# Will this change to a Trainium2 kernel pass its check?

The kernel runs 3 model parts in a row (gemma, jetmoe, whisper) on the 8 cores of one Trainium2 chip. It is written with Tile and Bass and kept as a source tree under src/, which a build step joins into one file. The check builds it, runs it in the instruction-level simulator with the race detector on, and compares the outputs with a reference. The source before the change passes.

## The change

~~~diff
--- /dev/null
+++ b/src/common/pipeline.py
@@ -0,0 +1,42 @@
+from src.common.kernel import ALU
+from src.common.order import mm
+def held(tiles):
+    return [getattr(t, "tile", t) for t in tiles]
+class Semaphores:
+    def __init__(self, tc, name, sets):
+        self.sets = [[tc.alloc_semaphore(f"{name}{n}{part}") for part in ("a", "b", "act", "out")] for n in range(sets)]
+        self.turns = 0
+    def next(self):
+        n, use = self.turns % len(self.sets), self.turns // len(self.sets) + 1
+        self.turns += 1
+        return (*self.sets[n], use)
+def group(k, out, pairs, sem):
+    pairs = list(pairs)
+    for n, (lhsT, rhs) in enumerate(pairs):
+        last = k.nc.tensor.matmul(out, lhsT, rhs, start=n == 0, stop=n == len(pairs) - 1)
+    last.then_inc(sem, 1)
+    return len(pairs)
+def gated(k, sems, gate, up, func, act, out, tiles):
+    nc = k.nc
+    a, b, acted, done, use = sems.next()
+    with k.tc.tile_critical(name="gated", done={(done, 1): held(tiles)}):
+        n = group(k, *gate, a) + group(k, *up, b)
+        nc.scalar.wait_ge(a, use)
+        nc.scalar.activation(act, gate[0], func).then_inc(acted, 1)
+        nc.vector.wait_ge(acted, use)
+        nc.vector.wait_ge(b, use)
+        nc.vector.tensor_tensor(out, act, up[0], ALU.mult).then_inc(done, 1)
+    yield mm(n, gate[0].shape[-1])
+def copied(k, sems, ps, pairs, out, tiles):
+    nc = k.nc
+    a, _, _, done, use = sems.next()
+    with k.tc.tile_critical(name="copied", done={(done, 1): held(tiles)}):
+        n = group(k, ps, pairs, a)
+        if sems.turns % 2:
+            nc.scalar.wait_ge(a, use)
+            nc.scalar.copy(out, ps).then_inc(done, 1)
+        else:
+            nc.vector.wait_ge(a, use)
+            nc.vector.tensor_copy(out, ps).then_inc(done, 1)
+    yield mm(n, ps.shape[-1])
+
--- a/src/common/stream.py
+++ b/src/common/stream.py
@@ -1,41 +1,58 @@
 from src.common.arena import width
 SEMAPHORES = 12
 PACKET = 13000
+class Place:
+    def __init__(self, name, shape, dtype, sources):
+        self.name, self.shape, self.dtype, self.sources = name, shape, dtype, sources
+        self.tile, self.span, self.released = None, None, False
+    def __getitem__(self, index):
+        assert self.tile is not None, f"{self.name} is used before the ring has room for it"
+        return self.tile[index]
 class Stream:
     def __init__(self, tc, arena, span):
         self.tc, self.nc, self.arena = tc, tc.nc, arena
         self.base, self.size = arena.spans[span]
         self.cursor, self.turn = 0, 0
+        self.waiting, self.live = [], []
         self.sems = [tc.alloc_semaphore(f"stream{n}") for n in range(SEMAPHORES)]
     def room(self, name, shape, dtype):
-        t = self._next(name, shape, dtype)
-        self.nc.vector.memset(t[0:1, 0, 0:1], 0.0)
-        return t
-    def _take(self, shape, dtype):
-        need = width(dtype)
-        for n in shape[1:]:
-            need *= n
-        need = (need + 63) // 64 * 64
-        if self.cursor + need > self.size:
-            self.cursor = 0
-        self.cursor += need
-        return self.base + self.cursor - need
-    def _next(self, name, shape, dtype):
-        return self.arena.raw(name, shape, dtype, self._take(shape, dtype))
+        return self.load(name, shape, dtype)
     def load(self, name, shape, dtype, *sources):
-        t = self._next(name, shape, dtype)
+        place = Place(name, shape, dtype, sources)
+        self.waiting.append(place)
+        return place
+    def release(self, *places):
+        for p in places:
+            p.released = True
+        self.live = [p for p in self.live if not p.released]
+        self.go_on()
+    def go_on(self):
+        while self.waiting:
+            place = self.waiting[0]
+            need = width(place.dtype)
+            for n in place.shape[1:]:
+                need *= n
+            need = (need + 63) // 64 * 64
+            at = self.cursor if self.cursor + need <= self.size else 0
+            if any(at < p.span[1] and p.span[0] < at + need for p in self.live):
+                return
+            self.cursor = at + need
+            place.span = (at, at + need)
+            place.tile = self.arena.raw(place.name, place.shape, place.dtype, self.base + at)
+            self.live.append(self.waiting.pop(0))
+            if place.sources:
+                self._start(place)
+    def _start(self, place):
+        t, done, n = place.tile, {}, 0
         sem = self.sems[self.turn % len(self.sems)]
         self.turn += 1
-        done = {}
         with self.tc.tile_critical(name="stream", done=done):
-            n = 0
-            for s in sources:
-                out, in_ = (s[0](t), s[1]) if isinstance(s, tuple) else (t[: shape[0]], s)
-                for a, b in self._pieces(in_, dtype):
+            for s in place.sources:
+                out, in_ = (s[0](t), s[1]) if isinstance(s, tuple) else (t[: place.shape[0]], s)
+                for a, b in self._pieces(in_, place.dtype):
                     self.nc.sync.dma_start(out=out[:, a:b], in_=in_[:, a:b]).then_inc(sem, 16)
                     n += 1
             done[(sem, 16 * n)] = [t]
-        return t
     @staticmethod
     def _pieces(source, dtype):
         rows = source.shape[1]
--- a/src/gemma/ffn.py
+++ b/src/gemma/ffn.py
@@ -1,15 +1,18 @@
 from src.common.arena import BF16, F32
-from src.common.kernel import ACT, ALU
-from src.common.order import mm
+from src.common.kernel import ACT
+from src.common.pipeline import copied, gated
 from src.common.rows import moving
 from src.gemma.config import D, FT, KT, TOK
 CHUNK = 384
-def to_rows(k, innerT, weight, i, send, columns):
+def to_rows(k, sems, innerT, weight, i, send, columns, last=False):
     for n in range(columns.start, columns.stop, CHUNK):
         ps = k.acc([128, CHUNK])
         blocks = [weight(f, n) for f in range(innerT.shape[1])]
-        yield from k.steps(ps[:], ((innerT[:, f, i * 128 : (i + 1) * 128], w) for f, w in enumerate(blocks)), CHUNK, 9)
-        k.evac(send[:, n - columns.start : n - columns.start + CHUNK], ps[:])
+        pairs = [(innerT[:, f, i * 128 : (i + 1) * 128], w) for f, (w, _) in enumerate(blocks)]
+        tiles = [innerT, ps, send, blocks[0][1]]
+        yield from copied(k, sems, ps[:], pairs, send[:, n - columns.start : n - columns.start + CHUNK], tiles)
+        if last:
+            k.stream.release(blocks[0][1])
 def load_hidden(k):
     blocks = []
     for b in range(3):
@@ -22,19 +25,14 @@
 def load_down(k):
     src = k.ins["gemma_w_down"].rearrange("(f p) d -> p f d", p=128)
     blocks = [k.stream.load("g_down", [128, FT, CHUNK], BF16, src[:, :, n : n + CHUNK]) for n in range(0, D, CHUNK)]
-    return lambda f, n: blocks[n // CHUNK][:, f, :]
-def hidden(k, hT, blocks, fs, tiles, hid):
-    nc, n = k.nc, 128 * len(tiles)
+    return lambda f, n: (blocks[n // CHUNK][:, f, :], blocks[n // CHUNK])
+def hidden(k, sems, hT, blocks, fs, tiles, hid):
+    n = 128 * len(tiles)
     at = slice(tiles.start * 128, tiles.stop * 128)
     for f in fs:
         b, j = divmod(f, 3)
-        cut = slice(j * 128, j * 128 + 128)
-        banks = []
-        for w in blocks[b]:
-            ps = k.acc([128, TOK])
-            yield from k.steps(ps[:, 0:n], ((w[:, kt, cut], moving(hT, kt, tiles)) for kt in range(KT)), n)
-            banks.append(ps)
+        g, u = k.acc([128, TOK]), k.acc([128, TOK])
+        product = [(ps[:, 0:n], [(w[:, kt, j * 128 : j * 128 + 128], moving(hT, kt, tiles)) for kt in range(KT)]) for ps, w in zip((g, u), blocks[b])]
         t = k.place("g_gelu", [128, TOK], F32, at=2048 * (f % 2))
-        nc.scalar.activation(t[:, 0:n], banks[0][:, 0:n], ACT.Gelu_apprx_tanh)
-        nc.vector.tensor_tensor(hid[:, f, at], t[:, 0:n], banks[1][:, 0:n], ALU.mult)
+        yield from gated(k, sems, *product, ACT.Gelu_apprx_tanh, t[:, 0:n], hid[:, f, at], [hT, *blocks[b], g, u, t, hid])
 
--- a/src/gemma/layer.py
+++ b/src/gemma/layer.py
@@ -1,5 +1,6 @@
 from src.common.arena import BF16
 from src.common.order import Event
+from src.common.pipeline import Semaphores
 from src.gemma import attention, ffn, front, qkv, stages
 from src.gemma.config import BLOCKS, D, FT, KT, TT
 SCATTERED, GATHERED = 8000, 6000
@@ -14,6 +15,7 @@
         self.send = [k.place("send", [128, D], BF16, at=4608 * (i % 2)) for i in range(8)]
         self.recv = [k.place("recv", [128, D], BF16, at=4608 * (i % 4)) for i in range(8)]
         self.hT = k.place("g_hT", [128, TT, 8, 288], BF16)
+        self.copies = Semaphores(k.tc, "copy", 3)
         self.ready = [Event() for _ in range(TT)]
         self.done = [Event() for _ in range(TT)]
     def load(self):
@@ -44,12 +46,13 @@
         def rows_out(i):
             attention.mix(k, p[i], self.v, f.rs, i, self.mixT)
             yield 1000
-            yield from ffn.to_rows(k, self.mixT, lambda f, n: self.wo[:, f, n : n + ffn.CHUNK], i, self.send[i], range(D))
+            yield from ffn.to_rows(k, self.copies, self.mixT, lambda f, n: (self.wo[:, f, n : n + ffn.CHUNK], self.wo), i, self.send[i], range(D))
             landed = round1.scatter(self.recv[i][:], self.send[i][:])
             k.line.spawn(self.middle(i, landed, round1), rank=1, delay=SCATTERED)
         for i in (0, 1):
             f.squares(i)
             yield from f.transpose(i, self.cols)
+            k.stream.release(f.x[i])
         f.scales(0)
         for i in (0, 1):
             yield from qkv.values(k, self.wv, f.xT[0], i, self.v)
@@ -58,21 +61,25 @@
         for i in (2, 3):
             f.squares(i)
             yield from f.transpose(i, self.cols)
+            k.stream.release(f.x[i])
         p.update(attention.weights(k, self.qT, self.kT, self.mask, (0, 1)))
         yield 600
         for i in (2, 3):
             yield from qkv.values(k, self.wv, f.xT[1], i, self.v)
+        k.stream.release(self.wv)
         f.scales(1)
         yield from rows_out(0)
         yield from rows_out(1)
         yield from qkv.fill(k, self.tabs, f.rs, 1)
         yield from group(1)
+        k.stream.release(self.wk, self.wq, *f.xT)
         yield from meanwhile(range(0, 4))
         p.update(attention.weights(k, self.qT, self.kT, self.mask, (2, 3)))
         yield 1200
         yield from meanwhile(range(4, 10))
         yield from rows_out(2)
         yield from rows_out(3)
+        k.stream.release(self.wo)
     def middle(self, i, landed, round1):
         k = self.k
         landed()
@@ -83,17 +90,18 @@
         arrivals[0]()
         k.line.fire(self.ready[i], 0)
     def inner(self):
-        args = (self.k, self.hT, self.blocks)
+        args = (self.k, self.k.gates, self.hT, self.blocks)
         yield self.ready[1]
         yield from ffn.hidden(*args, range(0, 3), range(0, 2), self.hid)
         yield self.ready[3]
-        yield from ffn.hidden(*args, range(0, 3), range(2, 4), self.hid)
-        yield from ffn.hidden(*args, range(3, FT), range(0, 4), self.hid)
+        for b in range(FT // 3):
+            yield from ffn.hidden(*args, range(3 * b, 3 * b + 3), range(0 if b else 2, 4), self.hid)
+            self.k.stream.release(*self.blocks[b])
     def outer(self, round2, after, last):
         k = self.k
         for i in range(TT):
             send, recv = self.send[4 + i], self.recv[4 + i]
-            yield from ffn.to_rows(k, self.hid, self.down, i, send, range(D))
+            yield from ffn.to_rows(k, self.copies, self.hid, self.down, i, send, range(D), i == TT - 1)
             landed = round2.scatter(recv[:], send[:])
             if i == TT - 1:
                 last()
--- a/src/jetmoe/experts.py
+++ b/src/jetmoe/experts.py
@@ -1,6 +1,7 @@
 from src.common.arena import BF16, F32
-from src.common.kernel import ACT, ALU
+from src.common.kernel import ACT
 from src.common.order import mm
+from src.common.pipeline import gated
 from src.jetmoe.config import BLOCK, CAP, D, FT, INNER, KT, SLOT_TILES
 def load(k):
     gate_up, down = [], []
@@ -15,16 +16,14 @@
         down.append(k.stream.load("m_down", [128, FT, w], BF16, src))
     return [gate_up[n : n + 2] for n in range(0, len(gate_up), 2)], down
 def hidden(k, hgT, blocks, hid, fs):
-    nc = k.nc
     for f in fs:
         b, at = divmod(f, 3)
         ps = k.acc([128, 2, CAP])
-        for n, w in enumerate(blocks[b]):
-            k.matmuls(ps[:, n, :], ((w[:, kt, at * 128 : at * 128 + 128], hgT[:, kt, :]) for kt in range(KT)))
+        product = [(ps[:, n, :], [(w[:, kt, at * 128 : at * 128 + 128], hgT[:, kt, :]) for kt in range(KT)]) for n, w in enumerate(blocks[b])]
         t = k.place("m_act", [128, CAP], F32, at=640 * (f % 2))
-        nc.scalar.activation(t[:], ps[:, 0, :], ACT.Silu)
-        nc.vector.tensor_tensor(hid[:, f, :], t[:], ps[:, 1, :], ALU.mult)
-        yield mm(2 * KT, CAP)
+        yield from gated(k, k.gates, *product, ACT.Silu, t[:], hid[:, f, :], [hgT, *blocks[b], ps, t, hid])
+        if at == 2 or f == FT - 1:
+            k.stream.release(*blocks[b])
 def shrink(k, hid, down, yT, y):
     nc = k.nc
     for n in range(KT):
@@ -33,6 +32,8 @@
         k.matmuls(ps[:], ((down[b][:, f, at * 128 : at * 128 + 128], hid[:, f, :]) for f in range(FT)))
         k.evac(yT[:, n, :], ps[:])
         yield mm(FT, CAP)
+        if at == 2 or n == KT - 1:
+            k.stream.release(down[b])
         if n % 4 == 1 and n > 4:
             yield from rows(k, yT, y, n - 5)
     yield 0, 400
--- a/src/jetmoe/layer.py
+++ b/src/jetmoe/layer.py
@@ -55,6 +55,7 @@
             if hs is not None:
                 yield from shared.back(k, hs, i - 1, self.hsT)
             hs = yield from shared.product(k, turned[i], i, self.w, self.slots)
+        k.stream.release(self.w)
         k.line.fire(self.shared, 0)
         yield 0, 1000
         yield from shared.back(k, hs, TT - 1, self.hsT)
--- a/src/schedule.py
+++ b/src/schedule.py
@@ -3,6 +3,7 @@
 from src.common.arena import BF16
 from src.common.kernel import ACT, Kernel
 from src.common.order import Event, Timeline
+from src.common.pipeline import Semaphores
 from src.gemma.config import WIDTH
 from src.gemma.layer import Gemma
 from src.jetmoe.gates import Slots
@@ -15,27 +16,29 @@
     with ExitStack() as stack:
         k = Kernel(tc, stack, sbuf_map(), ins, outs)
         k.line = Timeline()
+        k.gates = Semaphores(tc, "gate", 2)
         gemma, whisper = Gemma(k), Whisper(k)
         gemma.load_vectors()
         gemma.load()
         whisper.memory.load()
+        gemma.load_ffn()
+        moe = JetMoe(k, gemma)
+        moe.load()
+        whisper.load()
+        k.stream.go_on()
         gemma.rows.load()
         slots = Slots(k)
         whisper.load_vectors()
-        gemma.load_ffn()
+        landing = [Landing(k, f"y{n}") for n in range(2)]
         zero = k.place("c_zero", [128, WIDTH], BF16)
         k.nc.vector.memset(zero[:], 0.0)
-        landing = [Landing(k, f"y{n}") for n in range(2)]
-        for one in landing:
-            one.clear(zero)
-        moe = JetMoe(k, gemma)
-        moe.load()
-        whisper.load()
         rounds = k.exchange
         def main():
             gemma.prepare()
             yield from gemma.attend(rounds.open([*gemma.recv[0:4], gemma.hT], 8), whisper.memory.turn)
             yield from whisper.remember(gemma.cols[:, 54:57])
+            for one in landing:
+                one.clear(zero)
             k.line.spawn(slots.make(k), rank=4)
             moe.slots = slots
             whisper.prepare()
@@ -47,15 +50,15 @@
             yield from moe.main(lambda: rounds.open([*moe.recv, whisper.h_all[0]], 5))
             k.preload(ACT.Sqrt)
             yield moe.finished[0]
-            yield from whisper.main(rounds.current, moe.y1[0:64, 0, :], last_round, opened, crossing)
+            yield from whisper.main(rounds.current, moe.y1[0:64, 0, :], last_round, opened, collect)
         opened = Event()
         def last_round():
             yield moe.finished[3]
             rounds.open([*whisper.buffers, *(one.rows for one in landing)], SENDS + 2)
             k.line.fire(opened, 0)
-        def crossing():
-            for n, rows in enumerate((gemma.rows.y0, moe.y1)):
-                k.line.spawn(landing[n].collect(rounds.current, rows, outs[n]), rank=4, delay=6000 * n)
+            collect(0)
+        def collect(n):
+            k.line.spawn(landing[n].collect(rounds.current, (gemma.rows.y0, moe.y1)[n], outs[n]), rank=4)
         k.line.spawn(main(), rank=5)
         with tc.manual_schedule(engines={E.PE, E.Pool, E.Activation, E.DVE}):
             k.line.run()
--- a/src/whisper/layer.py
+++ b/src/whisper/layer.py
@@ -46,7 +46,7 @@
         ps = steps.summed(k, self.recv[n], columns)
         k.nc.vector.tensor_tensor(new, ps, new, ALU.add)
         yield 1500
-    def main(self, exchange, y1, last_round, opened, crossing):
+    def main(self, exchange, y1, last_round, opened, collect):
         k, c = self.k, self.cols
         nc = k.nc
         mask = selfattn.mask(k)
@@ -63,11 +63,11 @@
         part = steps.product(k, selfattn.pairs(k, k.mixT, self.wo), 640)
         yield from self.scattered(exchange, 0, part, 640, xs[0], self.bias["b_o"], xs[1])
         yield from self.gathered(exchange, 1, xs[1], st[1], c["g_c"], c["b_c"], ACT.Exp)
-        crossing()
         yield from cross.attend(k, k.hT, self.wcq, c, self.memory.kT, self.memory.v, exchange, self.every)
         part = steps.product(k, selfattn.pairs(k, k.mixT, self.wco), D)
         yield from self.scattered(exchange, 1, part, D, xs[1], self.bias["b_co"], xs[2])
         yield from self.gathered(exchange, 2, xs[2], st[2], c["g_m"], c["b_m"], ACT.Gelu_apprx_tanh)
+        collect(1)
         hid = ffn.hidden(k, k.hT, self.up, c["b_up"])
         part = steps.product(k, ffn.pairs(hid, self.down), D)
         yield from self.scattered(exchange, 2, part, D, xs[2], self.bias["b_down"], xs[3])
--- a/src/whisper/memory.py
+++ b/src/whisper/memory.py
@@ -22,6 +22,8 @@
                 k.nc.tensor.transpose(ps[:, j, :], self.mem[:, j, kt * 128 : kt * 128 + 128], k.consts.ident[:])
             k.evac(self.memT[:, kt, :], ps[:].rearrange("p j t -> p (j t)"))
             yield mm(RT, 128)
+        if tiles.stop == KT:
+            k.stream.release(self.mem)
     def keys(self, bias):
         k = self.k
         for m, (at, n) in enumerate(TILES):
@@ -30,6 +32,7 @@
                 k.matmuls(ps[0:n, :], ((self.w[0][:, kt, at : at + n], self.memT[:, kt, c : c + 384]) for kt in range(KT)))
                 k.nc.vector.tensor_scalar(self.kT[0:n, m, c : c + 384], ps[0:n, :], bias[0:n, m : m + 1], None, ALU.add)
                 yield mm(KT, 384)
+        k.stream.release(self.w[0])
     def values(self):
         k = self.k
         for f in range(RT):
@@ -37,4 +40,5 @@
             k.matmuls(ps[:], ((self.memT[:, kt, f * 128 : f * 128 + 128], self.w[1][:, kt, :]) for kt in range(KT)))
             k.nc.vector.tensor_tensor(self.v[:, f, :], ps[:], self.bias[:], ALU.add)
             yield mm(KT, MINE)
+        k.stream.release(self.w[1], self.memT)
 
~~~

## Review

Nothing has been printed yet beyond the change, which makes Stream's ring place a tile only once there is room for it and adds manual semaphores in tile_critical blocks. How does src/common/kernel.py allocate accumulators, place tiles, evacuate PSUM and order its matmuls?

~~~text
$ cat -n src/common/kernel.py | sed -n '1,56p'
1	import concourse.bass as bass
2	from concourse import mybir
3	from src.common.arena import Arena, F32
4	from src.common.consts import Consts
5	from src.common.exchange import Exchange
6	from src.common.order import mm
7	from src.common.stream import Stream
8	ACT = mybir.ActivationFunctionType
9	ALU = mybir.AluOpType
10	class Kernel:
11	    X = mybir.AxisListType.X
12	    ds = staticmethod(bass.ds)
13	    float32 = F32
14	    def __init__(self, tc, stack, spans, ins, outs):
15	        self.tc, self.nc, self.ins, self.outs = tc, tc.nc, ins, outs
16	        self.arena = Arena(tc, stack, spans)
17	        self.stream = Stream(tc, self.arena, "ring")
18	        self.exchange = Exchange(tc)
19	        self.consts = Consts(tc.nc, self.arena)
20	        self.pool_id = tc.nc.gpsimd.partition_id()
21	        self.flip = 0
22	    def place(self, name, shape, dtype, at=0):
23	        return self.arena.place(name, shape, dtype, at)
24	    def acc(self, shape, dtype=F32, ring=(0, 1, 2, 3)):
25	        return self.arena.bank(ring, shape, dtype)
26	    def fold(self, shape):
27	        return self.arena.bank((4,) if self.line.idle else (4, 5), shape, F32)
28	    def tr(self, shape, dtype=mybir.dt.bfloat16, ring=(6, 7)):
29	        return self.arena.bank(ring, shape, dtype)
30	    def evac(self, out, in_):
31	        self.flip += 1
32	        if self.flip % 2:
33	            self.nc.scalar.copy(out, in_)
34	        else:
35	            self.nc.vector.tensor_copy(out, in_)
36	    def matmuls(self, out, pairs):
37	        pairs = list(pairs)
38	        for n, (lhsT, rhs) in enumerate(pairs):
39	            self.nc.tensor.matmul(out, lhsT, rhs, start=n == 0, stop=n == len(pairs) - 1)
40	    def preload(self, func):
41	        t = self.place("c_table", [128, 1], F32)
42	        self.nc.scalar.activation(t[0:1, :], self.consts.row[0:1, 3:4], func)
43	    def keep_warm(self, bank):
44	        columns = 240
45	        out = self.arena.bank((bank,), [128, columns], F32)
46	        def idle(ns):
47	            for _ in range(int(0.7 * ns / mm(1, columns))):
48	                self.nc.tensor.matmul(out[:], self.consts.ident[:], self.consts.fold[:], start=True, stop=True)
49	        self.line.idle = idle
50	    def steps(self, out, pairs, columns, every=6):
51	        pairs = list(pairs)
52	        for n, (lhsT, rhs) in enumerate(pairs):
53	            self.nc.tensor.matmul(out, lhsT, rhs, start=n == 0, stop=n == len(pairs) - 1)
54	            if n % every == every - 1 and n < len(pairs) - 1:
55	                yield mm(every, columns)
56	        yield mm((len(pairs) - 1) % every + 1, columns)
~~~

How does src/common/arena.py, which kernel.py imports, give out raw tiles and placed tiles, and does it track which bytes are shared by two tiles?

~~~text
$ cat -n src/common/arena.py | sed -n '1,35p'
1	import concourse.bass as bass
2	from concourse import mybir
3	F32 = mybir.dt.float32
4	BF16 = mybir.dt.bfloat16
5	I32 = mybir.dt.int32
6	KB = 1024
7	SBUF_BYTES = 206 * KB
8	BANK = 2 * KB
9	def width(dtype):
10	    return 2 if dtype == BF16 else 4
11	class Arena:
12	    def __init__(self, tc, stack, spans):
13	        self.tc, self.spans = tc, spans
14	        self.pool = stack.enter_context(tc.tile_pool(name="arena", bufs=1))
15	        self.banks = stack.enter_context(tc.tile_pool(name="banks", bufs=1, space=bass.MemoryType.PSUM))
16	        self.turn = {}
17	        self.count = 0
18	    def place(self, name, shape, dtype, at=0):
19	        offset, size = self.spans[name]
20	        need = width(dtype)
21	        for n in shape[1:]:
22	            need *= n
23	        assert at + need <= size, f"{name}: {at} + {need} > {size}"
24	        assert offset + size <= SBUF_BYTES, f"{name} ends at {offset + size}"
25	        return self.raw(name, shape, dtype, offset + at)
26	    def raw(self, name, shape, dtype, offset):
27	        self.count += 1
28	        full = [128, *shape[1:]]
29	        t = self.pool.tile(full, dtype, name=f"{name}_{self.count}", offset=offset)
30	        return t
31	    def bank(self, ring, shape, dtype=F32):
32	        i = self.turn.get(ring, 0)
33	        self.turn[ring] = i + 1
34	        self.count += 1
35	        return self.banks.tile([128, *shape[1:]], dtype, name=f"ps{self.count}", offset=ring[i % len(ring)] * BANK)
~~~

Line 29 of src/common/arena.py passes explicit offsets to pool.tile; the arena lines do not show overlap tracking. Which pages of docs/ explain tile_critical and done?

~~~text
$ grep -rnE 'tile_critical|done=|done\b.*semaphore' docs
(library or docs, not printed)
~~~

The hits point to docs/trainium-docs/programming-models/02-tile.md, lines 86 to 160, for raw bodies and done. How do values count across sections?

~~~text
$ cat -n docs/trainium-docs/programming-models/02-tile.md | sed -n '78,157p'
(library or docs, not printed)
~~~

The page says that Tile adds no waits between the instructions of a body, that with done= it still orders an instruction of the body after earlier work on whichever tensors that instruction touches, and that a listed semaphore's count at entry is added to the body's own wait_ge; pipeline.py lists only the fourth semaphore of a set. Hazards: PE reaching a set's next increment before its ACT or DVE wait (2 gate or 3 copy sets against a 4-bank ring), body accesses left unordered, moved collects. What does docs/ say about semaphore races and the race detector?

~~~text
$ grep -rnE '[Ss]emaphore race|race detector|[Rr]ace-detect|detect_race|race_detect' docs
(library or docs, not printed)
~~~

The hits point to docs/trainium-docs/memories/02-psum.md lines 189 and 206, where unordered accesses of two engines to one PSUM bank and quadrant count as a conflict whatever their bytes. In gated() the ACT waits for semaphore a while PE continues with the up group. What exactly does that page make illegal?

~~~text
$ cat -n docs/trainium-docs/memories/02-psum.md | sed -n '174,226p'
(library or docs, not printed)
~~~

The page answers that any unordered pair of engines on one bank and quadrant conflicts. The change's pipeline.py gives ACT only a wait on semaphore a, and experts.hidden allocates one accumulator for both products. What are CAP and the other sizes in src/jetmoe/config.py, so that the span of ps within its bank can be worked out?

~~~text
$ cat -n src/jetmoe/config.py | sed -n '1,25p'
1	from src.gemma.config import BLOCKS, PARTS, WIDTH
2	D = 2048
3	KT = D // 128
4	TT = 4
5	INNER = 2816
6	FT = INNER // 128
7	SHARED = 176
8	TOKENS = 512
9	CAP = 160
10	REST = CAP - 128
11	BOTH = REST + SHARED - 128
12	BLOCK = 384
13	SLOT_TILES = ((0, 128), (128, REST))
14	EPS = 1e-5
15	CUTS = [(PARTS, 0, 128), (PARTS - 16, 128, WIDTH)]
16	ALL8 = ("core_a", "core_b", "hbm")
17	SPEC = {
18	    "jetmoe_w_gate": (ALL8, None, None),
19	    "jetmoe_w_up": (ALL8, None, None),
20	    "jetmoe_w_down": (ALL8, None, None),
21	    "jetmoe_w_sg": (None, ALL8),
22	    "jetmoe_w_su": (None, ALL8),
23	    "jetmoe_w_sd": (ALL8, None),
24	    "jetmoe_gates": (None, ALL8),
25	}
~~~

CAP 160 puts both products (2*160*4 = 1280 bytes) in one 2048-byte bank. Old hidden() left ps to Tile; now ACT reads ps[:, 0, :] with PE free to write ps[:, 1, :] in the same bank. The moved collects are still open. In src/schedule.py, when do remember, inner and outer start?

~~~text
$ cat -n src/schedule.py | sed -n '1,63p'
1	from contextlib import ExitStack
2	from concourse import mybir
3	from src.common.arena import BF16
4	from src.common.kernel import ACT, Kernel
5	from src.common.order import Event, Timeline
6	from src.gemma.config import WIDTH
7	from src.gemma.layer import Gemma
8	from src.jetmoe.gates import Slots
9	from src.jetmoe.layer import JetMoe
10	from src.outputs import Landing
11	from src.plan import sbuf_map
12	from src.whisper.layer import SENDS, Whisper
13	E = mybir.EngineType
14	def run(tc, ins, outs):
15	    with ExitStack() as stack:
16	        k = Kernel(tc, stack, sbuf_map(), ins, outs)
17	        k.line = Timeline()
18	        gemma, whisper = Gemma(k), Whisper(k)
19	        gemma.load_vectors()
20	        gemma.load()
21	        whisper.memory.load()
22	        gemma.rows.load()
23	        slots = Slots(k)
24	        whisper.load_vectors()
25	        gemma.load_ffn()
26	        zero = k.place("c_zero", [128, WIDTH], BF16)
27	        k.nc.vector.memset(zero[:], 0.0)
28	        landing = [Landing(k, f"y{n}") for n in range(2)]
29	        for one in landing:
30	            one.clear(zero)
31	        moe = JetMoe(k, gemma)
32	        moe.load()
33	        whisper.load()
34	        rounds = k.exchange
35	        def main():
36	            gemma.prepare()
37	            yield from gemma.attend(rounds.open([*gemma.recv[0:4], gemma.hT], 8), whisper.memory.turn)
38	            yield from whisper.remember(gemma.cols[:, 54:57])
39	            k.line.spawn(slots.make(k), rank=4)
40	            moe.slots = slots
41	            whisper.prepare()
42	            yield from gemma.inner()
43	            second = rounds.open([*gemma.recv[4:8], moe.h_all], 8)
44	            k.line.spawn(moe.share(), rank=4)
45	            yield from gemma.outer(second, moe.take_over(second), moe.hush)
46	            k.keep_warm(5)
47	            yield from moe.main(lambda: rounds.open([*moe.recv, whisper.h_all[0]], 5))
48	            k.preload(ACT.Sqrt)
49	            yield moe.finished[0]
50	            yield from whisper.main(rounds.current, moe.y1[0:64, 0, :], last_round, opened, crossing)
51	        opened = Event()
52	        def last_round():
53	            yield moe.finished[3]
54	            rounds.open([*whisper.buffers, *(one.rows for one in landing)], SENDS + 2)
55	            k.line.fire(opened, 0)
56	        def crossing():
57	            for n, rows in enumerate((gemma.rows.y0, moe.y1)):
58	                k.line.spawn(landing[n].collect(rounds.current, rows, outs[n]), rank=4, delay=6000 * n)
59	        k.line.spawn(main(), rank=5)
60	        with tc.manual_schedule(engines={E.PE, E.Pool, E.Activation, E.DVE}):
61	            k.line.run()
62	            rounds.close()
63	        print(f"PE timeline: {k.line.now / 1e3:.0f} us, waiting {k.line.stalls / 1e3:.0f} us")
~~~

The moved clear and collect concern Landing and the exchange. In src/outputs.py, where does Landing place its rows, and what do clear and collect write, send and wait for?

~~~text
$ cat -n src/outputs.py | sed -n '1,21p'
1	from src.common.arena import BF16
2	from src.gemma.config import BLOCKS, D, PARTS, WIDTH
3	class Landing:
4	    def __init__(self, k, name):
5	        self.k = k
6	        self.rows = k.nc.dram_tensor(name, [512, D], BF16)
7	    def clear(self, zero):
8	        wide = zero[:].unsqueeze(1).broadcast_to([128, BLOCKS, WIDTH])
9	        for i in range(4):
10	            at = self.rows[i * 128 : (i + 1) * 128, :].rearrange("p (b n) -> p b n", b=BLOCKS)
11	            self.k.nc.sync.dma_start(out=at, in_=wide)
12	    def place_of(self, rank):
13	        return self.rows[:, :].rearrange("(i r a) (b n) -> r b a i n", r=8, a=16, b=BLOCKS)[rank]
14	    def collect(self, exchange, mine, out):
15	        k = self.k
16	        own = self.place_of(0)
17	        for b in range(BLOCKS):
18	            k.nc.sync.dma_start(out=own[b], in_=mine[b * 16 : b * 16 + 16])
19	        exchange.to_first(self.place_of, mine[0:PARTS], self.rows[:, :])
20	        k.nc.sync.dma_start(out=out[:, :], in_=self.rows[:, 0 : out.shape[1]])
21	        yield 0
~~~

The order of sends and the counts of a round decide the moved collect. In src/common/exchange.py, which semaphores does a round use, who waits on them, and does the order of scatter, gather and collect matter to a count?

~~~text
$ cat -n src/common/exchange.py | sed -n '1,45p'
1	from concourse import mybir
2	from concourse.replica_groups import get_cc_xor_peer_info
3	Pool = mybir.EngineType.Pool
4	ALL = [list(range(8))]
5	SCATTER = "R (S a) d -> S (R a) d"
6	GATHER = "R p f -> S p R f"
7	GATHER_ROWS = "R (b a) n -> S (R a) (b n)"
8	class Round:
9	    def __init__(self, tc, cc):
10	        self.tc, self.cc, self.free = tc, cc, list(cc.sems)
11	    def _send(self, out, in_, **pattern):
12	        sem = self.free.pop(0)
13	        n = self.cc.remote_dma_broadcast_einops(out, in_, remote_sem=sem, **pattern)
14	        return lambda: self.cc.wait_inc(sem, n, acquire=[out])
15	    def scatter(self, recv, send):
16	        return self._send(recv, send, rearrange=SCATTER, sizes={"S": 8})
17	    def gather(self, every, mine):
18	        return self._send(every, mine, repeat=GATHER)
19	    def gather_rows(self, every, mine, blocks):
20	        return self._send(every, mine, repeat=GATHER_ROWS, sizes={"b": blocks})
21	    def to_first(self, place_of, mine, whole):
22	        sem = self.free.pop(0)
23	        for arm in self.tc.SwitchCoreId([Pool]):
24	            rank = arm.logical % 8
25	            peers = {r: get_cc_xor_peer_info(arm.logical, rank ^ r, node_id_4=arm.node_id_4) for r in range(8) if r != rank}
26	            if rank:
27	                to = peers[0]
28	                self.cc.remote_dma(
29	                    place_of(rank), mine, remote_sem=sem, pid=to.peer_pid, routing_id=to.peer_routing_id, dma_engine_mask=to.peer_dma_mask)
30	            else:
31	                self.cc.wait_entry_barrier(synchronizes=[whole])
32	                self.cc.wait_inc(sem, sum(p.peer_dma_mask.bit_count() for p in peers.values()), acquire=[whole])
33	class Exchange:
34	    def __init__(self, tc):
35	        self.tc, self.context = tc, None
36	    def open(self, outs, sends):
37	        self.close()
38	        self.context = self.tc.collective(replica_groups=ALL, shared_outs=[t[:, :] if len(t.shape) == 2 else t[:] for t in outs], sems=sends)
39	        self.current = Round(self.tc, self.context.__enter__())
40	        return self.current
41	    def close(self):
42	        if self.context:
43	            assert not self.current.free, f"{len(self.current.free)} sends of the round are missing"
44	            self.context.__exit__(None, None, None)
45	            self.context = None
~~~

Schedule lines 37 to 45 run attend, remember, inner, outer in sequence; collect(0), at rank 4, now precedes main's scatter, so to_first in a SwitchCoreId arm likely becomes the round's first send. What does lib/concourse/tile.py say of the entry barrier for a first send in an arm?

~~~text
$ grep -rnE 'entry.barrier|first send' lib/concourse/tile.py
(library or docs, not printed)
~~~

The hits point to lib/concourse/tile.py line 1416, which defines _entry_barrier_wait_once, and to line 2572, part of an assertion message for a switch on the partition id of which only some arms wait. Do lines 1416 to 1470 let each arm of a first Switch wait for itself?

~~~text
$ cat -n lib/concourse/tile.py | sed -n '1416,1475p'
(library or docs, not printed)
~~~

Lines 1416 to 1429 return the barrier wait for the collective's first operation in each basic block, so each arm likely carries its own; that likely settles the moved first send. The bank hazard in the expert's hidden() likely fires, and the reuse of semaphore a by PE stays open.

## Verdict

1. The change puts matmuls and their readers into tile_critical bodies with own semaphores, makes the ring place tiles once there is room (go_on(), which release() also calls), and moves Landing's clears and collects.
2. PSUM: before, the expert's hidden() was ordinary code that left ps to Tile. Tile adds no waits between the instructions of a body. gated() lets ACT start at semaphore a, which follows the gate group, while PE writes the up group; only DVE waits for b. Gemma gives g and u separate banks. JetMoe keeps one ps of 2*160*4 = 1280 bytes in a 2048-byte bank (arena.py lines 8 and 35). ACT reads ps[:, 0, :] while PE writes ps[:, 1, :], and nothing orders them. 02-psum.md line 206 calls this a conflict whatever the bytes.
3. Collect: sends pop semaphores in trace order; schedule.py and exchange.py show the same order on each core, and by tile.py lines 1416 to 1429, which give the barrier wait to the first operation in each basic block, each arm likely gets its own.
4. Open: PE may raise a set's a again before an older wait (3 copy sets, 4 banks). PE increments in order, so the older wait is likely still sound.
5. The bank conflict weighs most and likely fires: data race.

Forecast: data race.

## The check

~~~text
tile_stack_gemma_jetmoe_whisper.py: 36 modules, 1631 lines
E   concourse.bass_interp.WorkerRaceCondition: Worker process crashed during simulation: 1 (exit code 1), 2 (exit code 1), 3 (exit code 1), 4 (exit code 1), 5 (exit code 1), 6 (exit code 1), 7 (exit code 1), 8 (exit code 1)
E   Worker 1 raised bass_rust.PsumBankConflict: PSUM bank conflict (core 0): Activation READ(ps420_3157) and the earlier PE WRITE(ps420_3157) both use PSUM bank 0, partitions 0-31, and nothing orders them: the earlier instruction is PE instruction #2423 and engine Activation is only synchronized with PE instructions through #2420. Two engines may not access one 2048-byte PSUM bank within the same 32-partition quadrant at the same time, reads included and whether or not their bytes overlap (here partitions 0-127 on PE and 0-127 on Activation): the bank is one single-ported RAM per partition and the hardware does not arbitrate. On trn2 the NEFF runs to completion and NRT reports TRAINIUM_NC_ERROR_TYPE_PSUM_COLLISION (NRT_EXEC_COMPLETED_WITH_ERR, code 1004), a colliding read can return corrupted data and a colliding Activation or DVE write is mostly dropped; measured for every pairing of a PE write, an Activation read or write and a DVE read or write in one block, clean across quadrants and across banks. Order the two with a semaphore wait, or put them on different banks. (neuron-cc's s
E   Prior Instruction I-3179 :  PE Matmult out=[dt.float32@ps420_3157_set+160:[[320, 128], [1, 160]]] in=[dt.bfloat16@m_hgT_382_2814_set+320:[[2560, 128], [1, 160]], dt.bfloat16@m_up_322_2213_set+768:[[6144, 128], [1, 128]]] start_tensor_calc=False stop_tensor_calc=False tile_size=(128, 128) tile_position=(0, 0)  layer=timed_kernel
E   Current Instruction I-3194 : ACT Activation wait:S[DVE_88]>=219 out=[dt.float32@m_act_421_3158_set:[[160, 128], [1, 160]]] in=[dt.float32@ps420_3157_set:[[320, 128], [1, 160]], 0, 1, 0] func=ActivationFunctionType.Silu  update:S[gate0act]++1 layer=timed_kernel
E   Prior WRITE AP: PhysicalAccessPattern(ap=[[320, 128], [1, 160]], offset=160, dtype=dt.float32, dynamic_ap_info=None, memref='ps420_3157', memsetref='ps420_3157_set', shape_register=None, bass_ap=None)
E   Current READ AP: PhysicalAccessPattern(ap=[[320, 128], [1, 160]], offset=0, dtype=dt.float32, dynamic_ap_info=None, memref='ps420_3157', memsetref='ps420_3157_set', shape_register=None, bass_ap=None)
E   Prior Instruction Traceback:
E     File "test_sim_stack_gemma_jetmoe_whisper.py", line 1161, in test_tile_stack_gemma_jetmoe_whisper
E       _rtest()
E     File "test_sim_stack_gemma_jetmoe_whisper.py", line 867, in test_tile_stack_gemma_jetmoe_whisper
E       _ret = tile_stack_gemma_jetmoe_whisper_kernel(tc, ins, outs)
E     File "src/main.py:8, in tile_stack_gemma_jetmoe_whisper_kernel
E       schedule__run(tc, ins, outs)
E     File "src/schedule.py:64, in schedule__run
E       k.line.run()
E     File "src/common/order.py:30, in run
E       said = next(thread[2])
E     File "src/schedule.py:50, in main
E       yield from moe.main(lambda: rounds.open([*moe.recv, whisper.h_all[0]], 5))
E     File "src/jetmoe/layer.py:74, in main
E       yield from jetmoe_experts__hidden(k, hgT, self.blocks, hid, range(0, jetmoe_layer__BRANCH))
E     File "src/jetmoe/experts.py:24, in jetmoe_experts__hidden
E       yield from common_pipeline__gated(k, k.gates, *product, common_kernel__ACT.Silu, t[:], hid[:, f, :], [hgT, *blocks[b], ps, t, hid])
E     File "src/common/pipeline.py:23, in common_pipeline__gated
E       n = common_pipeline__group(k, *gate, a) + common_pipeline__group(k, *up, b)
E     File "src/common/pipeline.py:16, in common_pipeline__group
E       last = k.nc.tensor.matmul(out, lhsT, rhs, start=n == 0, stop=n == len(pairs) - 1)
E   Current Instruction Traceback:
E     File "test_sim_stack_gemma_jetmoe_whisper.py", line 1161, in test_tile_stack_gemma_jetmoe_whisper
E       _rtest()
E     File "test_sim_stack_gemma_jetmoe_whisper.py", line 867, in test_tile_stack_gemma_jetmoe_whisper
E       _ret = tile_stack_gemma_jetmoe_whisper_kernel(tc, ins, outs)
E     File "src/main.py:8, in tile_stack_gemma_jetmoe_whisper_kernel
E       schedule__run(tc, ins, outs)
E     File "src/schedule.py:64, in schedule__run
E       k.line.run()
E     File "src/common/order.py:30, in run
E       said = next(thread[2])
E     File "src/schedule.py:50, in main
E       yield from moe.main(lambda: rounds.open([*moe.recv, whisper.h_all[0]], 5))
...
E       yield from common_pipeline__gated(k, k.gates, *product, common_kernel__ACT.Silu, t[:], hid[:, f, :], [hgT, *blocks[b], ps, t, hid])
E     File "src/common/pipeline.py:25, in common_pipeline__gated
E       nc.scalar.activation(act, gate[0], func).then_inc(acted, 1)
E   (The other workers' errors are in this exception's `raised`, and on stderr.)
1 failed
~~~

## Finding the cause

The check answered: it reports PsumBankConflict between an ACT READ and a PE WRITE of ps420_3157, PE ordered through #2420 but not #2423, traced to experts.py line 24 and pipeline.py line 23. What do the changed lines of src/jetmoe/experts.py now read, for each use of ps?

~~~text
$ cat -n src/jetmoe/experts.py | sed -n '1,47p'
1	from src.common.arena import BF16, F32
2	from src.common.kernel import ACT
3	from src.common.order import mm
4	from src.common.pipeline import gated
5	from src.jetmoe.config import BLOCK, CAP, D, FT, INNER, KT, SLOT_TILES
6	def load(k):
7	    gate_up, down = [], []
8	    for f in range(0, INNER, BLOCK):
9	        w = min(BLOCK, INNER - f)
10	        for name in ("gate", "up"):
11	            src = k.ins[f"jetmoe_w_{name}"][0].rearrange("(k p) f -> p k f", p=128)[:, :, f : f + w]
12	            gate_up.append(k.stream.load(f"m_{name}", [128, KT, w], BF16, src))
13	    for n in range(0, D, BLOCK):
14	        w = min(BLOCK, D - n)
15	        src = k.ins["jetmoe_w_down"][0].rearrange("(f p) d -> p f d", p=128)[:, :, n : n + w]
16	        down.append(k.stream.load("m_down", [128, FT, w], BF16, src))
17	    return [gate_up[n : n + 2] for n in range(0, len(gate_up), 2)], down
18	def hidden(k, hgT, blocks, hid, fs):
19	    for f in fs:
20	        b, at = divmod(f, 3)
21	        ps = k.acc([128, 2, CAP])
22	        product = [(ps[:, n, :], [(w[:, kt, at * 128 : at * 128 + 128], hgT[:, kt, :]) for kt in range(KT)]) for n, w in enumerate(blocks[b])]
23	        t = k.place("m_act", [128, CAP], F32, at=640 * (f % 2))
24	        yield from gated(k, k.gates, *product, ACT.Silu, t[:], hid[:, f, :], [hgT, *blocks[b], ps, t, hid])
25	        if at == 2 or f == FT - 1:
26	            k.stream.release(*blocks[b])
27	def shrink(k, hid, down, yT, y):
28	    nc = k.nc
29	    for n in range(KT):
30	        b, at = divmod(n, 3)
31	        ps = k.acc([128, CAP])
32	        k.matmuls(ps[:], ((down[b][:, f, at * 128 : at * 128 + 128], hid[:, f, :]) for f in range(FT)))
33	        k.evac(yT[:, n, :], ps[:])
34	        yield mm(FT, CAP)
35	        if at == 2 or n == KT - 1:
36	            k.stream.release(down[b])
37	        if n % 4 == 1 and n > 4:
38	            yield from rows(k, yT, y, n - 5)
39	    yield 0, 400
40	    yield from rows(k, yT, y, KT - 4)
41	def rows(k, yT, y, n):
42	    for (at, w), out in zip(SLOT_TILES, y):
43	        ps = k.tr([128, 4, 128])
44	        for j in range(4):
45	            k.nc.tensor.transpose(ps[0:w, j, :], yT[:, n + j, at : at + w], k.consts.ident[:])
46	        k.evac(out[0:w, n * 128 : n * 128 + 512], ps[0:w].rearrange("p j d -> p (j d)"))
47	        yield 250
~~~

Lines 21 to 24 of src/jetmoe/experts.py answer: one ps holds both products, line 22 builds a product from each half, and line 24 hands both products to gated() and lists ps. Does the kernel pass when gate and up each get an accumulator of their own, as ffn.hidden in Gemma has them?

The message names PsumBankConflict on core 0: Activation reads ps420_3157 (bank 0, offset 0) while a PE matmul writes the same tensor at offset 160, and ACT is ordered with PE through #2420 but not #2423. In src/jetmoe/experts.py line 21 allocates one [128, 2, CAP] accumulator, 2*160*4 = 1280 bytes within one 2048-byte bank, and line 22 builds the two products on its halves, which line 24 hands to gated(). Line 23 of src/common/pipeline.py issues the gate group and then the up group; a is raised by the last gate matmul, and of a and b ACT waits for a only, so the Silu can read the bank while the up matmuls write it. Before the change the same accesses stood outside a critical section, where Tile serialises the accesses of PE and ACT to one bank of one tile. The gated() call in line 24 set it off.

~~~diff
--- a/src/jetmoe/experts.py
+++ b/src/jetmoe/experts.py
@@ -18,10 +18,10 @@
 def hidden(k, hgT, blocks, hid, fs):
     for f in fs:
         b, at = divmod(f, 3)
-        ps = k.acc([128, 2, CAP])
-        product = [(ps[:, n, :], [(w[:, kt, at * 128 : at * 128 + 128], hgT[:, kt, :]) for kt in range(KT)]) for n, w in enumerate(blocks[b])]
+        g, u = k.acc([128, CAP]), k.acc([128, CAP])
+        product = [(ps[:], [(w[:, kt, at * 128 : at * 128 + 128], hgT[:, kt, :]) for kt in range(KT)]) for ps, w in zip((g, u), blocks[b])]
         t = k.place("m_act", [128, CAP], F32, at=640 * (f % 2))
-        yield from gated(k, k.gates, *product, ACT.Silu, t[:], hid[:, f, :], [hgT, *blocks[b], ps, t, hid])
+        yield from gated(k, k.gates, *product, ACT.Silu, t[:], hid[:, f, :], [hgT, *blocks[b], g, u, t, hid])
         if at == 2 or f == FT - 1:
             k.stream.release(*blocks[b])
 def shrink(k, hid, down, yT, y):
~~~

The check likely passes: successive accumulators of the ring lie in different banks, so ACT reads g while PE writes u, and the overlap of Silu with the up group remains. Two banks per section also let two gate sets match the four-bank ring. A later race in a stage not yet reached stays possible.

~~~text
tile_stack_gemma_jetmoe_whisper.py: 36 modules, 1631 lines
Relative error of output 0 in the simulator: 6.394e-03
Relative error of output 1 in the simulator: 7.468e-03
Relative error of output 2 in the simulator: 9.029e-03
1 passed
~~~

The fix was run again with one part left out at a time (lines of the changed kernel):
- src/jetmoe/experts.py:21: needed; without it: E   NameError: name 'g' is not defined
- src/jetmoe/experts.py:24: needed; without it: E   NameError: name 'ps' is not defined

## Why

In src/jetmoe/experts.py, hidden() put the gate and up products into one accumulator, ps, in one PSUM bank. In gated() of src/common/pipeline.py, PE raises semaphore a with the last gate matmul and goes on to the up group; of a and b, ACT waits only for a before the Silu. The check reported PsumBankConflict on ps420_3157: ACT read at offset 0, PE wrote at offset 160, and nothing ordered them. With accumulators g and u from successive turns of the ring, the check passed; making ACT wait for b as well was not run. In these runs, one bank for both products passed in ordinary code and failed in a tile_critical body where ACT waited for the gate group but not the up group, whereas the same body passed with g and u in separate banks.

Read before the verdict: src/common/kernel.py:1-56, src/common/arena.py:1-35, docs/trainium-docs/programming-models/02-tile.md:78-157, docs/trainium-docs/memories/02-psum.md:174-226, src/jetmoe/config.py:1-25, src/schedule.py:1-63, src/outputs.py:1-21, src/common/exchange.py:1-45, lib/concourse/tile.py:1416-1475.
